# Will this change to a Trainium2 kernel pass its check?

The kernel runs 3 model parts in a row (siglip, confl, internlm) on the 8 cores of one Trainium2 chip. It is written with Tile and Bass and kept as a source tree under src/, which a build step joins into one file. The check builds it, runs it in the instruction-level simulator with the race detector on, and compares the outputs with a reference. The source before the change passes.

## The change

~~~diff
--- a/src/confl/load.py
+++ b/src/confl/load.py
@@ -42,9 +42,9 @@
             for j in range(TAPS):
                 op = nc.vector.tensor_scalar(s.diag[k][:, j, :], e.c.ident_b[:], s.taps[:, 8 * j + k : 8 * j + k + 1], None, op0=OP.mult)
         op.then_inc(dv, 1)
-def weights_ffn1(e, down):
-    n = "f1down" if down else "f1up"
-    e.stream.whole((getattr(e.cf, n), blocks(e.ins["confl_w_" + n])))
+def weights_ffn1(e):
+    s, i = e.cf, e.ins
+    e.stream.whole((s.f1up, blocks(i["confl_w_f1up"])), (s.f1down, blocks(i["confl_w_f1down"])))
 def weights_qkv(e):
     s, i = e.cf, e.ins
     e.stream.load(s.wqkv, [(s.wqkv[:, :, j * 128 : (j + 1) * 128], blocks(i["confl_w_" + n])) for j, n in enumerate("qkv")])
--- a/src/internlm/attn.py
+++ b/src/internlm/attn.py
@@ -44,43 +44,31 @@
         done[dv.at()] = aps(s.pb)
         after(nc.vector.tensor_tensor(d, d, total, OP.mult))
         for g in range(2):
-            dv(nc.vector.tensor_scalar(s.pdiag[:, :, g], c.ident_f[:], d[:, g : g + 1], None, op0=OP.mult))
+            dv(nc.vector.tensor_scalar(s.pdiag[:, g, :], c.ident_f[:], d[:, g : g + 1], None, op0=OP.mult))
         done[dv.at()] = aps(s.st, s.pf, s.pdiag, c.ident_f, s.small) + banks(e, 1, 2)
-def clear(e):
-    e.nc.gpsimd.memset(e.il.R[:], 0.0)
 def mix(e, Other):
     nc, s, A, c = e.nc, e.il, e.A, e.c
     pe, dv, ac = counts(e, "pe", "dv", "ac")
-    pt, ps = A.f32(3, 2, 2, B // 2), A.f32(0, 2 * B)
+    pt, ps = A.bf(3, 2, B), A.f32(0, 2, B)
     done = {}
     def part(first, last):
-        for t in range(first, last):
-            for q in range(2):
-                lhsT = s.V[t // 16][:, t % 16, q * 128 : (q + 1) * 128]
-                op = nc.tensor.matmul(ps[:, 4 * t : 4 * t + 4], lhsT=lhsT, rhs=s.R[:, t, q, :], start=False, stop=True, skip_group_check=True)
+        for b in range(first, last):
+            op = nc.tensor.matmul(ps[:, :, b], lhsT=s.V[b // 32][:, b % 32, :], rhs=s.PT[:, :, b], start=False, stop=True, skip_group_check=True)
         return op
     with e.tc.tile_critical(done=done):
         other = Other(e, pe, dv, ac)
-        for b in range(2):
-            rows = slice(64 * b, 64 * b + 64)
-            for q in range(2):
-                for g in range(2):
-                    lhsT = s.pb[:, g, :].rearrange("p (i q) -> p q i", q=2)[:, q, :]
-                    pick = c.ident_b[:].rearrange("p (t b) -> p b t", b=2)[:, b, :]
-                    op = nc.tensor.matmul(pt[rows, q, g, :], lhsT=lhsT, rhs=pick, start=True, stop=True, skip_group_check=True)
-            engine, count, copy = ((nc.vector, dv, nc.vector.tensor_copy), (nc.scalar, ac, nc.scalar.copy))[b]
-            engine.wait_ge(pe.sem, pe(op))
-            count(copy(s.R[rows, :, :, 2 * b : 2 * b + 2], pt[rows].rearrange("p q g t -> p t q g")))
-        nc.tensor.matmul(ps, lhsT=s.vb[:], rhs=s.pdiag[:].rearrange("p b g -> p (b g)"), start=True, stop=True)
-        for count in (dv, ac):
-            nc.tensor.wait_ge(count.sem, count.n)
-            done[count.at()] = aps(s.R) + banks(e, 3)
+        for g in range(2):
+            op = nc.tensor.transpose(pt[:, g, :], s.pb[:, g, :], c.ident_b[:])
+        nc.vector.wait_ge(pe.sem, pe(op))
+        nc.tensor.matmul(ps, lhsT=s.vb[:], rhs=s.pdiag[:], start=True, stop=True)
+        nc.tensor.wait_ge(dv.sem, dv(nc.vector.tensor_copy(s.PT[:], pt)))
+        done[dv.at()] = aps(s.PT) + banks(e, 3)
         other.total()
-        part(0, 32)
+        part(0, 64)
         other.center()
-        nc.scalar.wait_ge(pe.sem, pe(part(32, 64)))
-        done[pe.at()] = aps(s.pb, s.vb, s.pdiag, s.R, *s.V, c.ident_b) + banks(e, 0, 3)
-        ac(nc.scalar.copy(s.mixT[:].rearrange("p (g b) -> p g b", g=2), ps.rearrange("p (b g) -> p g b", g=2)))
+        nc.scalar.wait_ge(pe.sem, pe(part(64, B)))
+        done[pe.at()] = aps(s.pb, s.vb, s.pdiag, s.PT, *s.V, c.ident_b) + banks(e, 0, 3)
+        ac(nc.scalar.copy(s.mixT[:], ps.rearrange("p g b -> p (g b)")))
         done[ac.at()] = aps(s.mixT)
         other.variance()
         other.out(0)
--- a/src/internlm/cache.py
+++ b/src/internlm/cache.py
@@ -25,7 +25,6 @@
                 nc.vector.wait_ge(pe, 1)
                 nc.vector.tensor_copy(dst, src).then_inc(dv, 1)
 def load_values(e, chunks):
-    past = e.ins["internlm_v_past"].rearrange("(t b) o (i q) e -> b i (t o) (q e)", b=2, q=2)
-    for c in chunks:
-        e.stream.load(e.il.V[c], [(e.il.V[c][64 * b : 64 * b + 64, :, :], past[b, :, 16 * c : 16 * c + 16, :]) for b in range(2)])
+    past = e.ins["internlm_v_past"].rearrange("b o s e -> s (b o) e")
+    e.stream.whole(*[(e.il.V[c], past[:, c * 32 : c * 32 + 32, :]) for c in chunks])
 
--- a/src/internlm/plan.py
+++ b/src/internlm/plan.py
@@ -8,7 +8,7 @@
     "wqkv": (OLD, [128, 16, 512], BF),
     "wo": (W_C + 16384, [128, 16, 256], BF),
     **{f"KT{c}": (KT + 2048 * c, [128, 8, 128], BF) for c in range(16)},
-    **{f"V{c}": (W_A + 8192 * c, [128, 16, 256], BF) for c in range(4)},
+    **{f"V{c}": (W_A + 8192 * c, [128, 32, 128], BF) for c in range(4)},
     "z": (MID + 2048, [128, 8, 128], BF),
     "sq": (MID + 4096, [128, 8, 128], BF),
     "rowsz": (MID + 6144, [128, 1024], BF),
@@ -22,8 +22,8 @@
     "st": (OLD + 9984, [128, 2, 128], F32),
     "pf": (OLD + 11008, [128, 2, 128], F32),
     "pb": (OLD + 12032, [128, 2, 128], BF),
-    "R": (MID + 16384, [128, 64, 2, 4], BF),
-    "pdiag": (OLD + 13056, [128, 128, 2], BF),
+    "PT": (OLD + 12544, [128, 2, 128], BF),
+    "pdiag": (OLD + 13056, [128, 2, 128], BF),
     "mixT": (OLD + 13568, [128, 256], BF),
     "y2": (OLD + 14080, [128, 256], BF),
     "yall": (W_B + 4096, [128, 8, 256], BF),
--- a/src/schedule.py
+++ b/src/schedule.py
@@ -10,7 +10,7 @@
     sg_qkv.head(e)
     e.pid_pool = e.nc.gpsimd.partition_id()
     sg_load.weights(e)
-    cf_load.weights_ffn1(e, False)
+    cf_load.weights_ffn1(e)
     cf_load.rows(e)
     il_load.rows(e)
     consts.edges(e)
@@ -26,9 +26,8 @@
     cf_load.rotary(e)
     e.stream.after(e.sg.hall1)
     cf_load.weights_qkv(e)
-    cf_load.weights_ffn1(e, True)
     cache.load_values(e, range(0, 2))
-    cache.load_keys(e, range(8, 12))
+    cache.load_keys(e, range(8, 10))
     cf_load.diagonals(e, range(0, 1))
     keep_warm(e, 7, 1)
     sg_ffn.up(e)
@@ -52,7 +51,7 @@
     cf_ffn.total(e)
     cf_qkv.normed(e)
     cf_qkv.halo(e)
-    cache.turn_keys(e, range(8, 11), by_act=True)
+    cache.turn_keys(e, range(8, 10), by_act=True)
     cf_load.diagonals(e, range(7, 8))
     keep_warm(e, 5, 4)
     e.stream.after(e.cf.hall1)
@@ -68,29 +67,30 @@
     sg_ffn.send(e)
     cf_proj.project(e)
     e.stream.after(e.cf.mixr)
-    cache.load_keys(e, range(12, 16))
+    cache.load_keys(e, range(10, 16))
     cf_load.weights_ffn2(e)
     sg_ffn.store(e)
     cf_qkv.release(e)
     conv.gate(e)
     il_load.weights_qkv(e)
-    cache.load_values(e, range(2, 4))
     cf_ffn.prepare(e, "f2", e.cf.f2up, 0)
     conv.taps(e)
     conv.finish(e)
     cf_ffn.norm_second(e)
-    cache.turn_keys(e, range(11, 16))
+    cache.turn_keys(e, range(10, 16))
     il_qkv.merge(e, range(0, 5))
-    keep_warm(e, 5, 8)
+    keep_warm(e, 5, 4)
     last.ahead(e)
     il_qkv.merge(e, range(5, 8))
     last.ahead_down(e)
     e.stream.after(e.cf.recvz)
-    il_load.weights_out(e)
+    cache.load_values(e, range(2, 3))
     last.others(e)
     last.norm_ahead(e)
     last.others_end(e)
-    il_attn.clear(e)
+    e.stream.after(e.cf.recv2)
+    cache.load_values(e, range(3, 4))
+    il_load.weights_out(e)
     keep_warm(e, 7, 0, e.il.w)
 def internlm(e):
     il_qkv.qkv(e)
~~~

## Review

The diff reshapes V0-V3, adds PT, drops R and changes pdiag in src/internlm/plan.py, so placement comes first. Question: which offsets do the lines of this plan give each tile, and which tiles share the regions W_A, OLD and MID?

~~~text
$ cat -n src/internlm/plan.py | sed -n '1,60p'
1	from src.common.arena import BF, CONST, F32, KT, MID, W_A, W_B, W_C
2	OLD = W_A + 32768
3	PLAN = {
4	    "rows": (MID + 11520, [128, 128], BF),
5	    "cols": (CONST + 5952, [128, 16], F32),
6	    "cos": (CONST + 1824, [128, 64], BF),
7	    "sin": (CONST + 1952, [128, 64], BF),
8	    "wqkv": (OLD, [128, 16, 512], BF),
9	    "wo": (W_C + 16384, [128, 16, 256], BF),
10	    **{f"KT{c}": (KT + 2048 * c, [128, 8, 128], BF) for c in range(16)},
11	    **{f"V{c}": (W_A + 8192 * c, [128, 16, 256], BF) for c in range(4)},
12	    "z": (MID + 2048, [128, 8, 128], BF),
13	    "sq": (MID + 4096, [128, 8, 128], BF),
14	    "rowsz": (MID + 6144, [128, 1024], BF),
15	    "mall": (OLD, [128, 8, 256], BF),
16	    "qr": (OLD + 4096, [128, 3, 128], F32),
17	    "t1": (OLD + 5632, [128, 3, 128], F32),
18	    "t2": (OLD + 7168, [128, 3, 128], F32),
19	    "small": (OLD + 8704, [128, 128], F32),
20	    "vb": (OLD + 9216, [128, 128], BF),
21	    "qT": (OLD + 9472, [128, 2, 128], BF),
22	    "st": (OLD + 9984, [128, 2, 128], F32),
23	    "pf": (OLD + 11008, [128, 2, 128], F32),
24	    "pb": (OLD + 12032, [128, 2, 128], BF),
25	    "R": (MID + 16384, [128, 64, 2, 4], BF),
26	    "pdiag": (OLD + 13056, [128, 128, 2], BF),
27	    "mixT": (OLD + 13568, [128, 256], BF),
28	    "y2": (OLD + 14080, [128, 256], BF),
29	    "yall": (W_B + 4096, [128, 8, 256], BF),
30	    **{f"w{k}": (W_B + 8192 + 1024 * k, [128, 512], BF) for k in range(8)},
31	    "tmp": (MID + 25600, [128, 2, 512], F32),
32	}
33	ARRIVALS = ("mall", "yall")
~~~

Lines 11 to 28 put V0-V3 at W_A, 8192 bytes apart; pb ends at OLD+12544, where PT would start, and PT (2*128*2 = 512 bytes) ends at pdiag's OLD+13056, inside wqkv's range. The diff also moves the load of f1down of e.cf earlier, up to that of f1up. Question: where does the cf plan place f1up, f1down and its other tiles against W_A?

~~~text
$ cat -n src/confl/plan.py | sed -n '1,60p'
1	from src.common.arena import ACT, BF, CONST, F32, MID, W_A, W_B, W_C
2	from src.confl.config import K, W, WW
3	PLAN = {
4	    "rows": (MID + 8448, [128, 128], BF),
5	    "rows2": (CONST + 768, [128, 128], BF),
6	    "rows3": (MID + 8704, [128, 128], BF),
7	    "cst": (MID + 8960, [128, 2, 4, 32], BF),
8	    "rep": (MID + 9472, [128, 2, 4, 128], BF),
9	    "cols": (CONST + 2432, [128, 128], F32),
10	    "cols2": (CONST + 2944, [128, 36], F32),
11	    "b16": (CONST + 5664, [128, 128], BF),
12	    "taps": (CONST + 3104, [128, 120], F32),
13	    "cos": (CONST + 3584, [128, 512], BF),
14	    "sin": (CONST + 4608, [128, 512], BF),
15	    "f1up": (W_B, [128, K, 512], BF),
16	    "f1down": (W_B + 8192, [128, 4, 1024], BF),
17	    "wqkv": (W_C, [128, K, 384], BF),
18	    "wo": (W_C + 6144, [128, K, 1024], BF),
19	    "pw1a": (W_A + 16384, [128, 4, 2048], BF),
20	    "pw1b": (W_A + 32768, [128, 4, 2048], BF),
21	    "pw2": (W_B, [128, K, 1024], BF),
22	    "f2up": (W_C, [128, K, 512], BF),
23	    "f2down": (W_C + 8192, [128, 4, 1024], BF),
24	    **{f"diag{k}": (MID + 3840 * k, [128, 15, 128], BF) for k in range(8)},
25	    "xf": (ACT, [128, K, W], F32),
26	    "xb": (ACT + 2048, [128, K, W], F32),
27	    "cen": (ACT + 4096, [128, K, WW], F32),
28	    "sq": (ACT + 6592, [128, K, WW], BF),
29	    "h0": (ACT + 7840, [128, 4, W], BF),
30	    "h1": (ACT + 8352, [128, 4, W], BF),
31	    "hall0": (ACT + 9216, [128, 8, 4 * W], BF),
32	    "hall1": (ACT + 13312, [128, 8, 4 * W], BF),
33	    **{f"hid{m}": (ACT + 22528 + 1024 * m, [128, 512], BF) for m in range(4)},
34	    "rall": (ACT + 18432, [128, 8, W], F32),
35	    "xm": (ACT + 50432, [128, K, W], BF),
36	    "cb": (ACT + 51456, [128, K, W], BF),
37	    **{f"send{i}": (ACT + 27648 + 3072 * i, [128, 8, 192 if i < 2 else 128], BF) for i in range(3)},
38	    **{f"recv{i}": (ACT + 36864 + 3072 * i, [128, 8, 192 if i < 2 else 128], BF) for i in range(3)},
39	    "hs": (ACT + 20480, [128, K, 14], F32),
40	    "halo": (ACT + 22528, [128, 10, K, 14], F32),
41	    "qraw": (ACT + 27648, [128, 2, 512], BF),
42	    "k": (ACT + 29696, [128, 512], BF),
43	    "q0": (ACT + 30720, [128, 512], BF),
44	    "q1": (ACT + 48416, [128, 512], BF),
45	    "t1": (ACT + 31744, [128, 2, 512], BF),
46	    "t2": (ACT + 36864, [128, 2, 512], BF),
47	    "v": (ACT + 40960, [128, 4, 2, 65], BF),
48	    "P": (ACT + 9216, [128, 5, 512], BF),
49	    "small": (ACT + 20928, [128, 64], F32),
50	    "PT": (ACT + 31744, [128, 2, 4, 526], BF),
51	    "mixs": (ACT + 42016, [78, 8, 128], BF),
52	    "vT": (ACT + 44064, [128, 512], BF),
53	    "mixr": (ACT + 45088, [78, 8, 128], BF),
54	    "mixT": (ACT + 21184, [128, K, WW], BF),
55	    "xw": (ACT + 31744, [128, K, WW], F32),
56	    "xa": (ACT + 34240, [128, K, WW], F32),
57	    "sig": (ACT + 36736, [128, K, WW], F32),
58	    "u": (ACT + 39232, [128, K, WW], BF),
59	    "cv": (ACT + 27648, [128, K, W], F32),
60	    "hn0": (ACT + 29696, [128, 4, W], BF),
~~~

f1up takes W_B and f1down starts at W_B+8192; pw1a at W_A+16384 (4*2048*2 = 16384 bytes) lies exactly under V2 and V3, and diag0-diag7 fill MID. Who lay in W_B before is not shown yet. Question: in src/schedule.py, what order do the loads and the stream.after marks have?

~~~text
$ cat -n src/schedule.py | sed -n '1,80p'
1	from src.common import consts
2	from src.common.order import keep_warm
3	from src.confl import attn as cf_attn, conv, ffn as cf_ffn, last, load as cf_load, out as cf_out, proj as cf_proj, qkv as cf_qkv
4	from src.internlm import attn as il_attn, cache, load as il_load, out as il_out, qkv as il_qkv
5	from src.siglip import attn as sg_attn, ffn as sg_ffn, load as sg_load, proj as sg_proj, qkv as sg_qkv
6	def siglip(e):
7	    sg_load.first(e)
8	    e.pid_dve = e.nc.vector.partition_id()
9	    keep_warm(e, 5, 12)
10	    sg_qkv.head(e)
11	    e.pid_pool = e.nc.gpsimd.partition_id()
12	    sg_load.weights(e)
13	    cf_load.weights_ffn1(e, False)
14	    cf_load.rows(e)
15	    il_load.rows(e)
16	    consts.edges(e)
17	    sg_attn.attention(e)
18	    sg_proj.residual_in(e)
19	    sg_ffn.prepare(e)
20	    keep_warm(e, 6, 18)
21	    e.stream.after(e.sg.mixr)
22	    cache.load_keys(e, range(0, 8))
23	    sg_proj.project(e)
24	    cf_load.vectors(e)
25	    il_load.vectors(e)
26	    cf_load.rotary(e)
27	    e.stream.after(e.sg.hall1)
28	    cf_load.weights_qkv(e)
29	    cf_load.weights_ffn1(e, True)
30	    cache.load_values(e, range(0, 2))
31	    cache.load_keys(e, range(8, 12))
32	    cf_load.diagonals(e, range(0, 1))
33	    keep_warm(e, 7, 1)
34	    sg_ffn.up(e)
35	    cf_load.diagonals(e, range(1, 2))
36	    sg_ffn.down(e)
37	    cf_ffn.prepare(e, "f1", e.cf.f1up, 6)
38	    keep_warm(e, 6, 5)
39	    sg_ffn.total(e)
40	def confl(e):
41	    cf_ffn.norm_first(e)
42	    cf_load.diagonals(e, range(2, 5))
43	    cache.turn_keys(e, range(0, 5), by_act=True)
44	    keep_warm(e, 5, 4)
45	    e.stream.after(e.cf.hall1)
46	    cf_load.weights_out(e)
47	    il_load.angles(e)
48	    cf_ffn.first(e)
49	    cf_qkv.prepare(e)
50	    cf_load.diagonals(e, range(5, 7))
51	    cache.turn_keys(e, range(5, 8), by_act=True)
52	    cf_ffn.total(e)
53	    cf_qkv.normed(e)
54	    cf_qkv.halo(e)
55	    cache.turn_keys(e, range(8, 11), by_act=True)
56	    cf_load.diagonals(e, range(7, 8))
57	    keep_warm(e, 5, 4)
58	    e.stream.after(e.cf.hall1)
59	    cf_load.weights_pw1(e, 0)
60	    cf_load.weights_pw1(e, 1)
61	    cf_load.weights_pw2(e)
62	    cf_qkv.qkv(e)
63	    arrived = cf_attn.attention(e)
64	    cf_proj.window(e)
65	    sg_ffn.turned(e)
66	    keep_warm(e, 5, 6)
67	    arrived(hold=True)
68	    sg_ffn.send(e)
69	    cf_proj.project(e)
70	    e.stream.after(e.cf.mixr)
71	    cache.load_keys(e, range(12, 16))
72	    cf_load.weights_ffn2(e)
73	    sg_ffn.store(e)
74	    cf_qkv.release(e)
75	    conv.gate(e)
76	    il_load.weights_qkv(e)
77	    cache.load_values(e, range(2, 4))
78	    cf_ffn.prepare(e, "f2", e.cf.f2up, 0)
79	    conv.taps(e)
80	    conv.finish(e)
~~~

The cf plan fixed the offsets of f1up, f1down and pw1a but named no writer of W_B ahead of them; the diff loads f1up and f1down right after the siglip weights. Question: which siglip tiles lie in W_B and W_A, and do they overlap f1up, f1down or V0 and V1?

~~~text
$ cat -n src/siglip/plan.py | sed -n '1,55p'
1	from src.common.arena import ACT, BF, CONST, F32, KT, MID, W_A, W_B
2	from src.siglip.config import K, W
3	PLAN = {
4	    "rows": (KT + 27648, [128, 128], BF),
5	    "cols": (CONST + 1824, [128, 72], F32),
6	    "b16": (CONST + 5920, [128, 9], BF),
7	    "wqkv": (W_A, [128, 3, K, 144], BF),
8	    "wo": (W_A + 7776, [128, K, 1152], BF),
9	    "wup": (W_A + 28512, [128, K, 538], BF),
10	    "wdown": (W_A + 38208, [128, 5, 1152], BF),
11	    **{f"xin{t}": (KT + 2304 * t, [128, 1152], BF) for t in range(4)},
12	    "xn": (KT + 9216, [128, 4, 1152], BF),
13	    "hT": (KT + 18432, [128, K, 512], BF),
14	    **{n: (ACT + 27648 + 1024 * i, [128, 512], BF) for i, n in enumerate(("q0", "q1", "k0", "k1"))},
15	    "v": (ACT + 31744, [128, 4, 2, 73], BF),
16	    "P": (KT + 9216, [128, 5, 512], BF),
17	    "PT": (ACT + 36000, [128, 2, 4, 512], BF),
18	    "small": (ACT + 51584, [128, 64], F32),
19	    "top": (ACT + 51840, [128, 16], F32),
20	    "mixs": (ACT + 44512, [64, 8, 144], BF),
21	    "mixr": (ACT + 46816, [64, 8, 144], BF),
22	    "xo": (ACT + 49120, [64, 1152], BF),
23	    "mixT": (ACT, [128, K, W], BF),
24	    "ga16": (ACT + 51424, [128, 2, K], BF),
25	    "ga": (ACT + 51488, [128, 2, K], F32),
26	    "x1": (ACT + 1152, [128, K, W], F32),
27	    "xb": (ACT + 3456, [128, K, W], F32),
28	    "rall": (ACT + 5760, [128, 8, W], F32),
29	    "sq": (ACT + 8064, [128, K, W], BF),
30	    "hall0": (ACT + 9216, [128, 8, 4 * W], BF),
31	    "hall1": (ACT + 13312, [128, 8, 5 * W], BF),
32	    "h0": (ACT + 18432, [128, 4, W], BF),
33	    "h1": (ACT + 18944, [128, 5, W], BF),
34	    **{f"hid{m}": (ACT + 19584 + 1024 * m, [128, 512], BF) for m in range(5)},
35	    "xm": (ACT + 24704, [128, K, W], BF),
36	    **{f"send{i}": (ACT + 27648 + 3072 * i, [128, 8, 192], BF) for i in range(3)},
37	    **{f"recv{i}": (ACT + 36864 + 3072 * i, [128, 8, 192], BF) for i in range(3)},
38	    "yT": (ACT + 47264, [128, K, W], BF),
39	    "yn": (ACT + 49280, [128, 576], BF),
40	    "yall": (ACT + 9216, [128, 8, 576], BF),
41	}
42	ARRIVALS = ("mixr", "hall0", "hall1", "rall", "recv0", "recv1", "recv2", "yall")
~~~

No siglip offset names W_B itself; wdown ends at W_A+38208+11520 = W_A+49728, and wqkv with wo cover V0 to V2 in W_A. In the schedule V2 and V3 now move from line 77 to behind recvz and recv2. Question: what do the last lines order around those loads, and what follows them?

~~~text
$ cat -n src/schedule.py | sed -n '76,115p'
76	    il_load.weights_qkv(e)
77	    cache.load_values(e, range(2, 4))
78	    cf_ffn.prepare(e, "f2", e.cf.f2up, 0)
79	    conv.taps(e)
80	    conv.finish(e)
81	    cf_ffn.norm_second(e)
82	    cache.turn_keys(e, range(11, 16))
83	    il_qkv.merge(e, range(0, 5))
84	    keep_warm(e, 5, 8)
85	    last.ahead(e)
86	    il_qkv.merge(e, range(5, 8))
87	    last.ahead_down(e)
88	    e.stream.after(e.cf.recvz)
89	    il_load.weights_out(e)
90	    last.others(e)
91	    last.norm_ahead(e)
92	    last.others_end(e)
93	    il_attn.clear(e)
94	    keep_warm(e, 7, 0, e.il.w)
95	def internlm(e):
96	    il_qkv.qkv(e)
97	    il_attn.scores(e, lambda: last.sums(e))
98	    il_attn.mix(e, last.Norm)
99	    keep_warm(e, 2, 8)
100	    cf_out.turned(e)
101	    cf_out.send(e)
102	    il_out.rows(e)
103	    il_out.store_rows(e)
104	    cf_out.store(e)
105	    il_out.output(e)
106	def run(e):
107	    siglip(e)
108	    confl(e)
109	    internlm(e)
~~~

The diff replaces stream.load by stream.whole for the values and gives whole two pairs for f1up and f1down; the schedule lines showed stream.after marks ahead of other loads. Question: how does src/common/stream.py queue and count whole, load and after?

~~~text
$ cat -n src/common/stream.py | sed -n '1,60p'
1	RINGS = {"sync": 16, "scalar": 2, "gpsimd": 2}
2	class Stream:
3	    def __init__(self, tc):
4	        self.tc, self.turn = tc, dict.fromkeys(RINGS, 0)
5	        self.ring = {q: [tc.alloc_semaphore(f"load_{q}{i}") for i in range(n)] for q, n in RINGS.items()}
6	    def load(self, tile, parts, queue="sync"):
7	        sem = self.ring[queue][self.turn[queue] % RINGS[queue]]
8	        self.turn[queue] += 1
9	        with self.tc.tile_critical(done={(sem, 16 * len(parts)): [tile[:]]}):
10	            for out, src in parts:
11	                getattr(self.tc.nc, queue).dma_start(out=out, in_=src).then_inc(sem, 16)
12	    def whole(self, *items, queue="sync"):
13	        for tile, src in items:
14	            self.load(tile, [(tile[:], src)], queue)
15	    def rows(self, rows, parts):
16	        at, items = 0, []
17	        for vec, n, w in parts:
18	            items.append((rows[at : at + n, 0:w], vec.rearrange("(a b) -> a b", b=w)))
19	            at += n
20	        self.load(rows, items)
21	    def after(self, tile):
22	        sync = self.tc.nc.sync
23	        sync.keepalive_nop([sync.lower_ap(tile[:])])
24	def blocks(ap):
25	    return ap.rearrange("(k p) f -> p k f", p=128)
~~~

stream.load takes ring semaphores in turn, 16 on sync (lines 1, 7 and 8), each tile completing at 16 times its parts, and after() puts a nop on sync. The schedule puts V2 behind recvz, V3 and wo behind recv2. Question: which calls in src/confl/load.py use the stream, in which loops, and on which queue?

~~~text
$ grep -rnE 'stream\.|queue=|^def |range\(' src/confl/load.py
7:def rows(e):
9:    e.stream.rows(s.rows, [(i["confl_" + n][:], 8, 128) for n in VEC])
11:    e.stream.rows(s.rows2, [(i["confl_" + n][:], r, 128) for n, r in VEC2])
12:    e.stream.load(s.rows3, [(s.rows3[0:120, :], i["confl_taps"].rearrange("j (k p) -> (j k) p", p=128))])
13:    e.stream.load(s.cst, [(s.cst[:, n, :, :], i["confl_" + c].rearrange("(t p) f -> p t f", p=128)) for n, c in enumerate(("cos", "sin"))])
14:def vectors(e):
22:def rotary(e):
28:            for t in range(4):
29:                rep = s.rep[:, n, t, :].rearrange("p (q f) -> p q f", q=4)
33:            for t in range(4):
38:def diagonals(e, blocks):
42:            for j in range(TAPS):
45:def weights_ffn1(e, down):
47:    e.stream.whole((getattr(e.cf, n), blocks(e.ins["confl_w_" + n])))
48:def weights_qkv(e):
50:    e.stream.load(s.wqkv, [(s.wqkv[:, :, j * 128 : (j + 1) * 128], blocks(i["confl_w_" + n])) for j, n in enumerate("qkv")])
51:def weights_out(e):
52:    e.stream.whole((e.cf.wo, blocks(e.ins["confl_w_o"])))
53:def weights_pw1(e, half):
55:    e.stream.whole((w, blocks(e.ins["confl_w_pw1"])[:, 4 * half : 4 * half + 4, :]))
56:def weights_pw2(e):
57:    e.stream.whole((e.cf.pw2, blocks(e.ins["confl_w_pw2"])))
58:def weights_ffn2(e):
60:    e.stream.whole((s.f2up, blocks(i["confl_w_f2up"])), (s.f2down, blocks(i["confl_w_f2down"])))
~~~

The ring in stream.py counts every load, so the number of loads that each key and value call makes matters, and the diff changes both. Question: in src/internlm/cache.py, how are keys and values loaded, how does turn_keys wait, and which engines and banks does it take?

~~~text
$ cat -n src/internlm/cache.py | sed -n '1,35p'
1	from src.common.order import aps, banks, sems
2	CHUNKS, RUN = 16, 8
3	def load_keys(e, chunks):
4	    past = e.ins["internlm_k_past"].rearrange("b o s e -> (b o s) e")
5	    for c in chunks:
6	        e.stream.whole((e.il.KT[c], past[c * 1024 : c * 1024 + 1024, :].rearrange("(p j) e -> p j e", j=RUN)))
7	def turn_keys(e, chunks, by_act=False):
8	    nc, A = e.nc, e.A
9	    pe, dv, ac = sems(e, "pe", "dv", "ac")
10	    for c in chunks:
11	        kt, bank = e.il.KT[c], 6 + c % 2
12	        on_act = by_act or c % 2
13	        who = ac if on_act else dv
14	        with e.tc.tile_critical(done={(pe, 1): aps(e.c.ident_b) + banks(e, bank), (who, 1): [kt[:], *banks(e, bank)]}):
15	            ps = A.bf(bank, 8, 128)
16	            for j in range(RUN):
17	                op = nc.tensor.transpose(ps[:, j, :], kt[:, j, :], e.c.ident_b[:])
18	            op.then_inc(pe, 1)
19	            dst = kt[:].rearrange("p b (j a) -> p j b a", j=RUN)
20	            src = ps.rearrange("p j (b a) -> p j b a", b=8)
21	            if on_act:
22	                nc.scalar.wait_ge(pe, 1)
23	                nc.scalar.copy(dst, src).then_inc(ac, 1)
24	            else:
25	                nc.vector.wait_ge(pe, 1)
26	                nc.vector.tensor_copy(dst, src).then_inc(dv, 1)
27	def load_values(e, chunks):
28	    past = e.ins["internlm_v_past"].rearrange("(t b) o (i q) e -> b i (t o) (q e)", b=2, q=2)
29	    for c in chunks:
30	        e.stream.load(e.il.V[c], [(e.il.V[c][64 * b : 64 * b + 64, :, :], past[b, :, 16 * c : 16 * c + 16, :]) for b in range(2)])
~~~

The diff drops R at MID+16384 with its clear and adds PT and a new pdiag layout in mix. Question: in src/internlm/attn.py, what writes pb and pdiag before mix, in what shapes, and what are the waits within scores and mix?

~~~text
$ cat -n src/internlm/attn.py | sed -n '1,80p'
1	from concourse import mybir
2	from src.common.order import aps, banks, counts, table
3	from src.internlm.cache import RUN
4	from src.internlm.config import B, SCALE
5	OP, AF, AX = mybir.AluOpType, mybir.ActivationFunctionType, mybir.AxisListType
6	def scores(e, fill):
7	    nc, s, A, c = e.nc, e.il, e.A, e.c
8	    pe, dv, ac = counts(e, "pe", "dv", "ac")
9	    new, mx, nm, total, d = (s.small[:, a : a + 2] for a in (8, 10, 12, 14, 16))
10	    ps, turned = A.f32(1, 2, B), A.f32(2, 2, B)
11	    done = {}
12	    def after(op):
13	        nc.vector.wait_ge(dv.sem, dv(op))
14	    with e.tc.tile_critical(done=done):
15	        for b in range(B):
16	            op = nc.tensor.matmul(ps[:, :, b], lhsT=s.KT[b // 8][:, b % 8, :], rhs=s.qT[:, :, b], start=True, stop=True)
17	        nc.vector.wait_ge(pe.sem, pe(op))
18	        nc.tensor.wait_ge(dv.sem, dv(nc.vector.tensor_copy(s.st[:], ps)))
19	        for g in range(2):
20	            op = nc.tensor.transpose(turned[:, g, :], s.st[:, g, :], c.ident_f[:])
21	        nc.vector.wait_ge(pe.sem, pe(op))
22	        done[pe.at()] = aps(*s.KT, s.qT, s.st, c.ident_f) + banks(e, 1, 2)
23	        op, filled = fill()
24	        pe(op)
25	        done[pe.at()] = filled
26	        after(nc.vector.tensor_reduce(mx, turned, axis=AX.X, op=OP.max))
27	        after(nc.vector.tensor_tensor(mx, mx, new, OP.max))
28	        maximum = dv(nc.vector.tensor_scalar(nm, mx, -SCALE, None, op0=OP.mult))
29	        below = dv(nc.vector.tensor_tensor(d, new, mx, OP.subtract))
30	        nc.scalar.wait_ge(dv.sem, maximum)
31	        for g in range(2):
32	            ac(nc.scalar.activation(s.pf[:, g, :], turned[:, g, :], AF.Exp, bias=nm[:, g : g + 1], scale=SCALE, accum_out=total[:, g : g + 1]))
33	        nc.scalar.wait_ge(dv.sem, below)
34	        powers = ac(nc.scalar.activation(d, d, AF.Exp, scale=SCALE))
35	        done[ac.at()] = aps(s.pf, s.small) + banks(e, 2)
36	        ac(table(e, AF.Sqrt))
37	        done[ac.at()] = aps(c.scrap)
38	        nc.vector.wait_ge(ac.sem, powers)
39	        after(nc.vector.tensor_tensor(total, total, d, OP.add))
40	        after(nc.vector.reciprocal(total, total))
41	        for g in range(2):
42	            dst, src = s.pb[:, g, :].rearrange("p (a j) -> p a j", j=RUN), s.pf[:, g, :].rearrange("p (j a) -> p a j", j=RUN)
43	            dv(nc.vector.tensor_scalar(dst, src, total[:, g : g + 1], None, op0=OP.mult))
44	        done[dv.at()] = aps(s.pb)
45	        after(nc.vector.tensor_tensor(d, d, total, OP.mult))
46	        for g in range(2):
47	            dv(nc.vector.tensor_scalar(s.pdiag[:, :, g], c.ident_f[:], d[:, g : g + 1], None, op0=OP.mult))
48	        done[dv.at()] = aps(s.st, s.pf, s.pdiag, c.ident_f, s.small) + banks(e, 1, 2)
49	def clear(e):
50	    e.nc.gpsimd.memset(e.il.R[:], 0.0)
51	def mix(e, Other):
52	    nc, s, A, c = e.nc, e.il, e.A, e.c
53	    pe, dv, ac = counts(e, "pe", "dv", "ac")
54	    pt, ps = A.f32(3, 2, 2, B // 2), A.f32(0, 2 * B)
55	    done = {}
56	    def part(first, last):
57	        for t in range(first, last):
58	            for q in range(2):
59	                lhsT = s.V[t // 16][:, t % 16, q * 128 : (q + 1) * 128]
60	                op = nc.tensor.matmul(ps[:, 4 * t : 4 * t + 4], lhsT=lhsT, rhs=s.R[:, t, q, :], start=False, stop=True, skip_group_check=True)
61	        return op
62	    with e.tc.tile_critical(done=done):
63	        other = Other(e, pe, dv, ac)
64	        for b in range(2):
65	            rows = slice(64 * b, 64 * b + 64)
66	            for q in range(2):
67	                for g in range(2):
68	                    lhsT = s.pb[:, g, :].rearrange("p (i q) -> p q i", q=2)[:, q, :]
69	                    pick = c.ident_b[:].rearrange("p (t b) -> p b t", b=2)[:, b, :]
70	                    op = nc.tensor.matmul(pt[rows, q, g, :], lhsT=lhsT, rhs=pick, start=True, stop=True, skip_group_check=True)
71	            engine, count, copy = ((nc.vector, dv, nc.vector.tensor_copy), (nc.scalar, ac, nc.scalar.copy))[b]
72	            engine.wait_ge(pe.sem, pe(op))
73	            count(copy(s.R[rows, :, :, 2 * b : 2 * b + 2], pt[rows].rearrange("p q g t -> p t q g")))
74	        nc.tensor.matmul(ps, lhsT=s.vb[:], rhs=s.pdiag[:].rearrange("p b g -> p (b g)"), start=True, stop=True)
75	        for count in (dv, ac):
76	            nc.tensor.wait_ge(count.sem, count.n)
77	            done[count.at()] = aps(s.R) + banks(e, 3)
78	        other.total()
79	        part(0, 32)
80	        other.center()
~~~

Lines 42-48 write every pb and pdiag column, and d holds one value per row for each g, so pdiag as [g, b] fits the new ps layout; PT takes natural position order, matching the new V. Still open are W_B's base and overlap ordering. Question: what does src/common/arena.py set for the regions and how are overlapping tiles guarded?

~~~text
$ cat -n src/common/arena.py | sed -n '1,75p'
1	from concourse import mybir
2	BF, F32 = mybir.dt.bfloat16, mybir.dt.float32
3	SIZE = {BF: 2, F32: 4}
4	BASE = 16512
5	TOTAL = 212_800
6	CONST = 0
7	W_A = 6144
8	W_B = 55872
9	W_C = 72256
10	KT = 96832
11	MID = 129600
12	ACT = 160320
13	def nbytes(shape, dtype):
14	    n = SIZE[dtype]
15	    for d in shape[1:]:
16	        n *= d
17	    return n
18	class Arena:
19	    def __init__(self, nc):
20	        self.nc, self.placed = nc, {}
21	        self.slab = nc.alloc_sbuf_tensor("slab", [128, TOTAL + 32], mybir.dt.uint8)
22	        self.bank = [nc.alloc_psum_tensor(f"bank{i}", [128, 512], F32) for i in range(8)]
23	    def place(self, name, shape, dtype, offset):
24	        end = offset + nbytes(shape, dtype)
25	        assert offset % 32 == 0 and end <= TOTAL, (name, offset, end)
26	        self.placed[name] = (offset, end)
27	        return self.nc.alloc_sbuf_tensor_at(name, list(shape), dtype, offset=BASE + offset)
28	    def place_all(self, plan, prefix=""):
29	        return Placed({k: self.place(prefix + k, s, d, o) for k, (o, s, d) in plan.items()})
30	    def f32(self, b, *shape):
31	        return view(self.bank[b][:], shape)
32	    def bf(self, b, *shape):
33	        return view(self.bank[b][:].bitcast(BF), shape)
34	class Placed:
35	    def __init__(self, tensors):
36	        self.__dict__.update(tensors)
37	        for k, t in tensors.items():
38	            if k[-1].isdigit() and k.rstrip("0123456789") + "0" in tensors:
39	                self.__dict__.setdefault(k.rstrip("0123456789"), []).append(t)
40	def view(ap, shape):
41	    n = 1
42	    for d in shape:
43	        n *= d
44	    ap = ap[:, 0:n]
45	    if len(shape) == 1:
46	        return ap
47	    names = "abcd"[: len(shape)]
48	    return ap.rearrange(f"p ({' '.join(names)}) -> p {' '.join(names)}", **dict(zip(names, shape)))
~~~

W_B is 55872, exactly W_A+49728, so wdown ends where f1up begins, and f1down ends at 72256, W_C's base. Overlap guarding is not shown in arena.py. The new mark waits on recv2. Question: which lines of src/ name recvz, recv and pw1, and who writes or reads them?

~~~text
$ grep -rnE 'recv|pw1|f1down|\.after\(|def (others|ahead|total|center|variance|out|norm_ahead)' src
src/schedule.py:21:    e.stream.after(e.sg.mixr)
src/schedule.py:27:    e.stream.after(e.sg.hall1)
src/schedule.py:45:    e.stream.after(e.cf.hall1)
src/schedule.py:58:    e.stream.after(e.cf.hall1)
src/schedule.py:59:    cf_load.weights_pw1(e, 0)
src/schedule.py:60:    cf_load.weights_pw1(e, 1)
src/schedule.py:70:    e.stream.after(e.cf.mixr)
src/schedule.py:88:    e.stream.after(e.cf.recvz)
src/internlm/out.py:16:def output(e):
src/common/proj.py:4:def project(e, K, W, w, xb, out, copy, bank, used, recv=None, bias=None, src=None):
src/common/proj.py:9:    n0 = 2 if recv is not None else 0
src/common/proj.py:18:        if recv is not None:
src/common/proj.py:22:                    op = nc.tensor.transpose(ps[:, k - a, :], recv[:, k * 128 : (k + 1) * 128], c.ident_b[0:W, 0:W])
src/common/norm.py:69:def center(e, x, xm, K, W, eps, outs, sq, bank, used, after, spare):
src/common/ffn.py:30:def down(e, hid, width, w, send, recv):
src/common/ffn.py:58:        e.X.claim(f"recv{i}")
src/common/ffn.py:59:        e.X.scatter(recv[i][:], piece[:])
src/common/ffn.py:60:def total(e, recv, scale, xb, outs, used):
src/common/ffn.py:63:    bank, n = [3, 4, 0][: len(recv)], len(recv)
src/common/ffn.py:64:    done = {(pe, n): aps(c.ident_b, *recv) + banks(e, *bank), (dv, len(outs) * n): aps(*outs[1:], *used) + banks(e, *bank), (ac, 1): aps(c.scrap)}
src/common/ffn.py:69:        for i, piece in enumerate(recv):
src/common/ffn.py:78:def sums(e, recv, bank):
src/common/ffn.py:79:    for b, piece in zip(bank, recv):
src/common/ffn.py:82:    return op, aps(e.c.ident_b, *recv) + banks(e, *bank)
src/common/ffn.py:83:def added(e, dv, recv, bank, scale, xb, outs):
src/common/ffn.py:87:        for b, piece in zip(bank, recv):
src/common/exchange.py:16:    def scatter(self, recv, send):
src/common/exchange.py:17:        self.scattered(recv, send)()
src/common/exchange.py:18:    def scattered(self, recv, send):
src/common/exchange.py:21:            recv.rearrange("p r f -> p (r f)"), send.rearrange("p s f -> p (s f)"), remote_sem=sem, rearrange="R p (S f) -> S p (R f)", sizes={"S": 8}
src/common/exchange.py:23:        return lambda hold=False: self.cc.wait_inc(sem, inc, acquire=[recv], block_collective=hold)
src/common/exchange.py:43:    def grant_pieces(self, recv):
src/common/exchange.py:44:        for i, piece in enumerate(recv):
src/common/exchange.py:45:            self.grant(f"recv{i}", piece)
src/confl/proj.py:19:    proj.project(e, K, WW, s.wo, s.xw, s.xa, s.xaw, [0, 1, 2, 3], used, recv=s.mixr[:].rearrange("p r f -> p (r f)"), bias=bv, src=s.mixT)
src/confl/config.py:6:    "confl_w_f1up": (None, 8), "confl_b_f1up": (8,), "confl_w_f1down": (8, None),
src/confl/config.py:10:VEC = ("g_f1", "b_f1", "b_f1down", "g_a", "b_a", "b_o", "g_c", "b_c", "g_dw", "b_dw", "b_pw2", "g_f2", "b_f2", "b_f2down", "g_out", "b_out")
src/confl/config.py:12:VEC2 = (("b_pw1", 16), ("b_v", 8), ("b_f1up", 4), ("b_f2up", 4), ("b_q", 1), ("b_k", 1))
src/confl/config.py:13:COL2 = {"b_pw1": 0, "b_v": 16, "b_f1up": 24, "b_f2up": 28, "b_q": 32, "b_k": 33, "b_vln": 34}
src/confl/last.py:22:def ahead(e):
(82 lines in all)
~~~

The attn lines showed mix starting Other with the shared counts pe, dv and ac; the diff drops one ac increment and one tensor wait on ac ahead of other.total. Question: in src/confl/last.py, which counts and banks do lines 30-109 use?

~~~text
$ cat -n src/confl/last.py | sed -n '30,109p'
30	            up(e, m, 0, hidden[m], z)
31	        for m in range(2):
32	            up(e, m, 0, A.f32(m, OTHERS, 64), o)
33	        made = [pe(up(e, m, 1, hidden[m], z)) for m in range(4)]
34	        for m in range(2, 4):
35	            op = up(e, m, 0, A.f32(m, OTHERS, 64), o)
36	        pe(op)
37	        done[pe.at()] = aps(s.f2up, s.hall0, s.hall1) + banks(e, 0, 1, 2, 3, 4, 7)
38	        for i, bank in enumerate((4, 7)):
39	            part = A.f32(bank, 2, 128)
40	            nc.vector.wait_ge(pe.sem, made[2 * i + 1])
41	            nc.scalar.wait_ge(dv.sem, dv(nc.vector.tensor_tensor(part, part, rs.unsqueeze(1).to_broadcast([128, 2, 128]), OP.mult)))
42	            for m in (2 * i, 2 * i + 1):
43	                ac(nc.scalar.activation(s.hidz[m][:], part[:, m % 2, :], AF.Silu, bias=bias(e, m)))
44	                done[ac.at()] = aps(s.hidz[m])
45	        done[dv.at()] = aps(s.rall) + banks(e, 4, 7)
46	        done[ac.at()] += aps(s.cols2) + banks(e, 4, 7)
47	def ahead_down(e):
48	    nc, s, A = e.nc, e.cf, e.A
49	    pe, dv, ac = counts(e, "pe", "dv", "ac")
50	    done = {}
51	    with e.tc.tile_critical(done=done):
52	        for k in range(4):
53	            for m in range(8):
54	                op = nc.tensor.matmul(
55	                    A.f32(5 + m // 4, 4, 128)[:, m % 4, :], lhsT=s.f2down[:, k, m * 128 : (m + 1) * 128], rhs=s.hidz[k][:],
56	                    start=k == 0 and m % 4 == 0, stop=k == 3, skip_group_check=True,
57	                )
58	                if k == 3 and m % 4 == 3:
59	                    pe(op)
60	        done[pe.at()] = aps(s.f2down, *s.hidz) + banks(e, 5, 6)
61	        out = s.sendz[:].rearrange("p c (m a j) -> p m a c j", m=8, a=2)
62	        for i in range(2):
63	            src = A.f32(5 + i, 4, 2, 8, 8)
64	            if i:
65	                nc.scalar.wait_ge(pe.sem, pe.n)
66	                for m in range(4):
67	                    op = nc.scalar.copy(out[:, 4 + m], src[:, m])
68	                ac(op)
69	            else:
70	                nc.vector.wait_ge(pe.sem, pe.n - 1)
71	                for m in range(4):
72	                    op = nc.vector.tensor_copy(out[:, m], src[:, m])
73	                dv(op)
74	        done[dv.at()] = aps(s.sendz) + banks(e, 5)
75	        done[ac.at()] = aps(s.sendz) + banks(e, 6)
76	    nc.gpsimd.tensor_copy(s.xbz[:].rearrange("p m (a j) -> p a m j", a=2), s.recvx[:, OTHERS:8, :].rearrange("p a (m j) -> p a m j", m=K))
77	    e.X.scatter(s.recvz[:], s.sendz[:])
78	class Piece:
79	    def __init__(self, e, i, pe):
80	        self.e, self.i, self.pe, self.full = e, i, pe, []
81	        self.n = e.cf.send[i].shape[2] // 64
82	        self.bank = [(0 if i % 2 else 5) + j for j in range(self.n)]
83	        self.todo = [(j, k) for j in range(self.n) for k in range(4)]
84	    def deal(self, count=None, ready=None):
85	        e, s = self.e, self.e.cf
86	        for j, k in self.todo[:count]:
87	            if ready and not j:
88	                e.nc.tensor.wait_ge(ready[0], ready[1][k])
89	            m = 3 * self.i + j
90	            op = e.nc.tensor.matmul(e.A.f32(self.bank[j], N), lhsT=s.f2down[:, k, m * 128 : (m + 1) * 128], rhs=s.hid[k][:, 0:N], start=k == 0, stop=k == 3)
91	            if k == 3:
92	                self.full.append(self.pe(op))
93	        self.todo = self.todo[count:] if count else []
94	    def empty(self, dv, ac, by_dve):
95	        nc, e, piece = self.e.nc, self.e, self.e.cf.send[self.i]
96	        for j, bank in enumerate(self.bank):
97	            dst, src = piece[:, 0:OTHERS, j * 64 : (j + 1) * 64], e.A.f32(bank, OTHERS, 64)
98	            if j in by_dve:
99	                nc.vector.wait_ge(self.pe.sem, self.full[j])
100	                dv(nc.vector.tensor_copy(dst, src))
101	            else:
102	                nc.scalar.wait_ge(self.pe.sem, self.full[j])
103	                ac(nc.scalar.copy(dst, src))
104	    def used(self):
105	        return aps(self.e.cf.send[self.i]) + banks(self.e, *self.bank)
106	    def scatter(self):
107	        self.e.X.claim(f"recv{self.i}")
108	        self.e.X.scatter(self.e.cf.recv[self.i][:], self.e.cf.send[self.i][:])
109	def others(e):
~~~

Last.py line 108 scatters recv2 in Piece.scatter and line 77 scatters recvz, while exchange.py line 23 acquires the receive tile. Norm's own lines were not shown, so its use of counts and banks stays open, as do ring reuse and the handling of overlaps in Tile. Question: does the changed kernel pass the check?

## Verdict

1. The change loads f1down early, moves V2, V3, wo and the key chunks 10 and 11 later, and replaces R by a transposed PT. 2. Memory: siglip wdown ends at W_A+49728 = 55872 = W_B; f1down spans W_B+8192 to 72256 = W_C, so the early load meets no siglip tile of the plan. PT fits between pb's end (OLD+12544) and pdiag (OLD+13056). V0-V3 keep their 8192 bytes; V2 and V3 still lie over pw1a and load later than before. 3. Values: the turned keys give positions a*8+j, attn.py line 42 restores natural order in pb, and PT[s,g,b] meets V[s,b,e]. The layouts of pdiag, ps and mixT agree in [g,b]. 4. Order in mix: the vector copy into PT waits on pe, and tensor waits on dv before part(0, 64). No scalar copy feeds PT, so the dropped ac wait guards nothing shown there. 5. Queue: recvz and recv2 are scattered from last.py lines 77 and 108; no printed line makes those sends need V2, V3 or wo, so a deadlock is unlikely. 6. Ring: V0 and V1 keep their turns; f1down moves ahead of the confl rows, KT0-KT7 and the confl wqkv, and the loads between on sync shift by one turn. How Tile orders reuse of a ring semaphore was not read: open, likely harmless. 7. Norm in last.py was not read: its use of counts and banks is open. The ring risk weighs most; the likely outcome is a pass.

Forecast: passes.

## The check

~~~text
tile_stack_siglip_confl_internlm.py: 37 modules, 1967 lines
Relative error of output 0 in the simulator: 3.684e-03
Relative error of output 1 in the simulator: 5.353e-03
Relative error of output 2 in the simulator: 6.357e-03
1 passed
~~~

## What the pass rests on

The check passed, with relative errors up to 6.357e-03 on output 2. PT is written by the vector engine and read by tensor inside one critical block. Question: in the changed src/internlm/attn.py, which wait stands between the copy into PT and the matmuls of part?

~~~text
$ cat -n src/internlm/attn.py | sed -n '44,78p'
44	        done[dv.at()] = aps(s.pb)
45	        after(nc.vector.tensor_tensor(d, d, total, OP.mult))
46	        for g in range(2):
47	            dv(nc.vector.tensor_scalar(s.pdiag[:, g, :], c.ident_f[:], d[:, g : g + 1], None, op0=OP.mult))
48	        done[dv.at()] = aps(s.st, s.pf, s.pdiag, c.ident_f, s.small) + banks(e, 1, 2)
49	def mix(e, Other):
50	    nc, s, A, c = e.nc, e.il, e.A, e.c
51	    pe, dv, ac = counts(e, "pe", "dv", "ac")
52	    pt, ps = A.bf(3, 2, B), A.f32(0, 2, B)
53	    done = {}
54	    def part(first, last):
55	        for b in range(first, last):
56	            op = nc.tensor.matmul(ps[:, :, b], lhsT=s.V[b // 32][:, b % 32, :], rhs=s.PT[:, :, b], start=False, stop=True, skip_group_check=True)
57	        return op
58	    with e.tc.tile_critical(done=done):
59	        other = Other(e, pe, dv, ac)
60	        for g in range(2):
61	            op = nc.tensor.transpose(pt[:, g, :], s.pb[:, g, :], c.ident_b[:])
62	        nc.vector.wait_ge(pe.sem, pe(op))
63	        nc.tensor.matmul(ps, lhsT=s.vb[:], rhs=s.pdiag[:], start=True, stop=True)
64	        nc.tensor.wait_ge(dv.sem, dv(nc.vector.tensor_copy(s.PT[:], pt)))
65	        done[dv.at()] = aps(s.PT) + banks(e, 3)
66	        other.total()
67	        part(0, 64)
68	        other.center()
69	        nc.scalar.wait_ge(pe.sem, pe(part(64, B)))
70	        done[pe.at()] = aps(s.pb, s.vb, s.pdiag, s.PT, *s.V, c.ident_b) + banks(e, 0, 3)
71	        ac(nc.scalar.copy(s.mixT[:], ps.rearrange("p g b -> p (g b)")))
72	        done[ac.at()] = aps(s.mixT)
73	        other.variance()
74	        other.out(0)
75	        other.out(1)
76	        for count, used in other.used().items():
77	            done[count.at()] = used + (banks(e, 0) if count is ac else [])
78	    e.X.gather(s.mall[:], s.mixT[:])
~~~

The diff shows other.total() between the copy into PT and part(0, 64). Question: where is class Norm in src/confl/last.py, and which waits of the tensor engine in that file could also cover the vector copy into PT?

~~~text
$ grep -rnE 'class |def |nc\.tensor\.' src/confl/last.py
12:def up(e, m, half, out, blocks):
17:        op = e.nc.tensor.matmul(out, lhsT=w, rhs=rhs, start=first, stop=4 * half + k == K - 1, skip_group_check=True)
19:def bias(e, m):
22:def ahead(e):
47:def ahead_down(e):
54:                op = nc.tensor.matmul(
78:class Piece:
79:    def __init__(self, e, i, pe):
84:    def deal(self, count=None, ready=None):
88:                e.nc.tensor.wait_ge(ready[0], ready[1][k])
90:            op = e.nc.tensor.matmul(e.A.f32(self.bank[j], N), lhsT=s.f2down[:, k, m * 128 : (m + 1) * 128], rhs=s.hid[k][:, 0:N], start=k == 0, stop=k == 3)
94:    def empty(self, dv, ac, by_dve):
104:    def used(self):
106:    def scatter(self):
109:def others(e):
132:def norm_ahead(e):
141:            op = nc.tensor.matmul(A.f32(4, 128), lhsT=c.ident_b[:], rhs=s.recvz[:, r, :], start=r == 0, stop=r == 7)
148:        nc.tensor.wait_ge(dv.sem, xm)
150:            op = nc.tensor.matmul(mean, lhsT=c.ones_b[:], rhs=s.xmz[:, k, :], start=k == 0, stop=k == K - 1)
155:        nc.tensor.wait_ge(ac.sem, ac(nc.scalar.activation(s.sqz[:], s.cenz[:], AF.Square)))
159:            op = nc.tensor.matmul(var, lhsT=c.ones_b[:], rhs=s.sqz[:, k, :], start=k == 0, stop=k == K - 1)
175:def others_end(e):
186:def sums(e):
188:class Norm:
189:    def __init__(self, e, pe, dv, ac):
195:    def total(self):
198:    def center(self):
200:        nc.tensor.wait_ge(dv.sem, self.added[0])
203:            op = nc.tensor.matmul(self.mean, lhsT=self.e.c.ones_b[:], rhs=s.xm[:, k, :], start=k == 0, stop=k == K - 1)
210:    def variance(self):
213:            nc.tensor.wait_ge(ac.sem, at)
215:                op = nc.tensor.matmul(self.var, lhsT=self.e.c.ones_b[:], rhs=self.sq[:, k, :], start=k == 0, stop=k == K - 1)
220:    def out(self, half):
231:    def used(self):
~~~

The lines showed that line 64 of src/internlm/attn.py holds the tensor wait between the copy into PT and part(0, 64). The grep shows a tensor wait in Norm.center at line 200 and none between lines 195 and 198. Question: does the run fail on PT once this wait is gone?

The tensor wait on dv in line 64 of src/internlm/attn.py orders the vector copy into PT before the matmuls of part, which read PT as rhs. Norm.total (lines 195 to 197 of src/confl/last.py) has no line on tensor, and Norm.center's wait in line 200 comes after part(0, 64). The patch keeps the copy and its increment and drops the wait. Tensor should then read PT before it is written, in bytes that wqkv held, since OLD+12544 lies inside its 16384 bytes.

~~~diff
--- a/src/internlm/attn.py
+++ b/src/internlm/attn.py
@@ -61,7 +61,7 @@
             op = nc.tensor.transpose(pt[:, g, :], s.pb[:, g, :], c.ident_b[:])
         nc.vector.wait_ge(pe.sem, pe(op))
         nc.tensor.matmul(ps, lhsT=s.vb[:], rhs=s.pdiag[:], start=True, stop=True)
-        nc.tensor.wait_ge(dv.sem, dv(nc.vector.tensor_copy(s.PT[:], pt)))
+        dv(nc.vector.tensor_copy(s.PT[:], pt))
         done[dv.at()] = aps(s.PT) + banks(e, 3)
         other.total()
         part(0, 64)
~~~

The build should succeed and the run should fail on internlm's PT: likely the read check reports PT as conflicting with wqkv in a matmul of part, line 56; otherwise the race detector should raise RaceCondition between that matmul and the copy.

~~~text
tile_stack_siglip_confl_internlm.py: 37 modules, 1967 lines
E   concourse.bass_interp.WorkerFailure: Worker process crashed during simulation: 3 (exit code 1), 5 (exit code 1), 7 (exit code 1), 8 (exit code 1)
E   Worker 3 raised RuntimeError: Attempt to read data for sbuf tensor timed_kernel/il_PT_290 (id: 203) accessed memory that's potentially conflicting with
E     - timed_kernel/il_wqkv_255 (debug: Some(OpDebugInfo(OpDebugInfoData { op_name: None, tensorizer_id: None, filename: Some("tile_stack_siglip_confl_internlm.py"), lineno: Some(30), bass_funcname: Some("common_arena__Arena.place"), kernel_name: Some("test_tile_stack_siglip_confl_internlm:timed_kernel"), 
E    [len(self.mem_ids) = 216]
E   caused by RuntimeError: in instruction I-4191: OpDebugInfo(OpDebugInfoData { op_name: None, tensorizer_id: None, filename: Some("tile_stack_siglip_confl_internlm.py"), lineno: Some(1384), bass_funcname: Some("internlm_attn__mix.<locals>.part"), kernel_name: Some("test_tile_stack_siglip_confl_internlm:timed_kernel"), 
E   (The other workers' errors are in this exception's `raised`, and on stderr.)
1 failed
~~~

## Why

The changed kernel passed. In mix of src/internlm/attn.py the vector engine copies the transposed pb into PT, and the tensor engine's wait on dv in line 64 stands between that copy and the matmuls of part, which read PT. With that wait removed and the increment kept, the run failed: in part, worker 3's read of PT met bytes potentially conflicting with wqkv, whose range covers PT at OLD+12544. This bears out that wait alone. The runs do not isolate the earlier load of f1down, the later loads of V2, V3, wo, KT10 and KT11, or the shifted turns of the ring semaphores. In these runs, the tile that mix fills by copies and reads in the matmuls of part held with tensor waits on the copies' counts, and PT failed without its wait.

Read before the verdict: src/internlm/plan.py:1-60, src/confl/plan.py:1-60, src/schedule.py:1-80, src/siglip/plan.py:1-55, src/schedule.py:76-115, src/common/stream.py:1-60, src/internlm/cache.py:1-35, src/internlm/attn.py:1-80, src/common/arena.py:1-75, src/confl/last.py:30-109.
